# Will this change to a Trainium2 kernel pass its check?

The kernel runs 3 model parts in a row (vith, minicpm2, bitnet) on the 8 cores of one Trainium2 chip. It is written with Tile and Bass and kept as a source tree under src/, which a build step joins into one file. The check builds it, runs it in the instruction-level simulator with the race detector on, and compares the outputs with a reference. The source before the change passes.

## The change

~~~diff
--- a/src/bitnet/ffn.py
+++ b/src/bitnet/ffn.py
@@ -7,29 +7,34 @@
 from src.common.matmul import accumulate
 def tiles():
     return [(f * c.FF_P, min(c.FF_P, FF_OWN - f * c.FF_P)) for f in range(c.FF_TILES)]
-def parts():
-    return [(c.FF_P, slice(0, c.FF_TILES - 1)), (FF_LAST, slice(c.FF_TILES - 1, c.FF_TILES))]
-def product(k, w):
-    nc, h, acc = k.nc, k.buf("b_h2T"), k.bank("mm", (c.FF_P, c.FF_TILES, c.T))
-    for f, (at, n) in enumerate(tiles()):
-        accumulate(nc, acc[:n, f, :], [(k.buf(w)[:, m, at : at + n], h[:, m, :]) for m in range(c.TILES)])
+HALVES = (range(0, 2), range(2, c.FF_TILES))
+def product(k, w, half):
+    nc, h, acc = k.nc, k.buf("b_h2T"), k.bank("mm", (c.FF_P, len(half), c.T))
+    for i, f in enumerate(half):
+        at, n = tiles()[f]
+        accumulate(nc, acc[:n, i, :], [(k.buf(w)[:, m, at : at + n], h[:, m, :]) for m in range(c.TILES)])
     return acc
-def up(k):
-    nc, hid = k.nc, k.buf("b_hid")
-    a, b = (k.scratch((c.FF_P, c.FF_TILES, c.T), F32, "row32", 3) for _ in range(2))
-    gate = product(k, "b_wg")
-    out_proj.spread_rms(k)
-    factor = [(n, f, k.buf("b_rms")[:n, :].unsqueeze(1).broadcast_to([n, f.stop - f.start, c.T])) for n, f in parts()]
-    for n, f, r in factor:
-        nc.vector.scalar_tensor_tensor(a[:n, f, :], gate[:n, f, :], 0.0, r, ALU.max, ALU.mult)
-        nc.scalar.square(a[:n, f, :], a[:n, f, :])
-        nc.vector.tensor_mul(a[:n, f, :], a[:n, f, :], r)
-    rise = product(k, "b_wu")
-    for n, f, r in factor:
-        nc.vector.tensor_mul(hid[:n, f, :], a[:n, f, :], rise[:n, f, :])
-def send(k):
+def parts(half):
+    if half is HALVES[0]:
+        return [(c.FF_P, slice(0, 2), slice(0, 2))]
+    return [(n, slice(i, i + 1), slice(f, f + 1)) for i, (f, n) in enumerate(((2, c.FF_P), (3, FF_LAST)))]
+def up(k, half):
+    nc, hid, n_tiles = k.nc, k.buf("b_hid"), len(half)
+    a = k.scratch((c.FF_P, n_tiles, c.T), F32, "row32", 3)
+    gate = product(k, "b_wg", half)
+    if half is HALVES[0]:
+        out_proj.spread_rms(k)
+    factor = [(n, i, f, k.buf("b_rms")[:n, :].unsqueeze(1).broadcast_to([n, i.stop - i.start, c.T])) for n, i, f in parts(half)]
+    for n, i, f, r in factor:
+        nc.vector.scalar_tensor_tensor(a[:n, i, :], gate[:n, i, :], 0.0, r, ALU.max, ALU.mult)
+        nc.scalar.square(a[:n, i, :], a[:n, i, :])
+        nc.vector.tensor_mul(a[:n, i, :], a[:n, i, :], r)
+    rise = product(k, "b_wu", half)
+    for n, i, f, r in factor:
+        nc.vector.tensor_mul(hid[:n, f, :], a[:n, i, :], rise[:n, i, :])
+def send(k, half):
     moves, every = [], box(k, "A0", CORES, c.FF_TILES, c.T)
-    for n, f in parts():
+    for n, i, f in parts(half):
         flat = lambda t: t.rearrange("p f t -> p (f t)")
         out = every[:n, :, f, :].rearrange("p r f t -> p r (f t)")
         moves.append(gather(out, flat(k.buf("b_hid")[:n, f, :]), "R p f -> S p R f"))
--- a/src/common/down.py
+++ b/src/common/down.py
@@ -1,6 +1,5 @@
-from src.common.dims import BF16, CORES, P
+from src.common.dims import BANK_F32, BF16, CORES, P
 from src.common.matmul import accumulate, accumulate_last, fold
-PAIR = 2
 def plan(arena, cfg, g, first, last):
     arena.buf(f"{cfg.name}_hid{g.name}", (cfg.FF_P, cfg.FF_TILES - 1, g.tokens), BF16, first, last)
     arena.buf(f"{cfg.name}_last{g.name}", (cfg.FF_P, g.tokens), BF16, first, last)
@@ -9,13 +8,15 @@
     return k.buf(f"{cfg.name}_last{g.name}")[:] if last else k.buf(f"{cfg.name}_hid{g.name}")[:, f, :]
 def partial(k, name, moving, w, buffers, part):
     nc, (rows, tokens), n = k.nc, moving[0].shape, part.shape[2]
-    for a in range(0, n, PAIR):
-        bank, acc = k.banks.whole("mm", (P, PAIR, tokens))
-        out = part[:, :, a : a + PAIR, :].rearrange("p s m t -> p m s t")
+    step = BANK_F32 // tokens
+    for a in range(0, n, step):
+        tiles = min(step, n - a)
+        bank, acc = k.banks.whole("mm", (P, tiles, tokens))
+        out = part[:, :, a : a + tiles, :].rearrange("p s m t -> p m s t")
         moved = acc.rearrange("p m (s t) -> p m s t", s=CORES)
         def fill():
             groups = []
-            for m in range(PAIR):
+            for m in range(tiles):
                 cols = slice((a + m) * P, (a + m + 1) * P)
                 groups.append((acc[:, m, :], [(w[:rows, i, cols], x) for i, x in enumerate(moving)]))
             if not a:
@@ -23,12 +24,12 @@
             return [accumulate(nc, *g) for g in groups][-1]
         def move(on_dve):
             return nc.vector.tensor_copy(out, moved) if on_dve else nc.scalar.copy(out, moved)
-        k.pipeline.step(name, (bank, *buffers, part), fill, move)
+        k.pipeline.step(name, (bank, *buffers), fill, move)
         yield
 def project(k, cfg, g, w, w_tile, part):
     moving = [hidden(k, cfg, g, f) for f in range(cfg.FF_TILES)]
     buffers = [k.buf(f"{cfg.name}_{n}{g.name}") for n in ("hid", "last")]
-    yield from partial(k, "down", moving, w, (*buffers, w_tile), part)
+    yield from partial(k, "down", moving, w, (*buffers, w_tile, part), part[:])
 def folded(k, recv):
     tiles, mine = recv.shape[2], recv.shape[3]
     acc = k.bank("ac", (P, tiles, mine))
--- a/src/minicpm2/out_proj.py
+++ b/src/minicpm2/out_proj.py
@@ -4,21 +4,18 @@
 from src.common.residual import add_scaled
 from src.minicpm2.config import C as c
 from src.minicpm2.config import MIX_P, MIX_TILES
-def turn(k, g):
-    mix, out = k.buf(f"m_mix{g.name}"), k.buf(f"m_mixT{g.name}")
-    ps = k.bank("tr", (MIX_P, MIX_TILES, g.tokens), BF16)
-    for t in range(g.chunks):
-        for i in range(MIX_TILES):
-            k.nc.tensor.transpose(ps[:, i, t * P : (t + 1) * P], mix[:, t, i * MIX_P : (i + 1) * MIX_P], k.buf("ident")[:])
-    for i in range(MIX_TILES):
-        by_owner = out[:, i, :].rearrange("p (r t j) -> p t r j", r=CORES, j=OWN)
-        k.copy(by_owner, ps[:, i, :].rearrange("p (t r j) -> p t r j", r=CORES, j=OWN))
-def project(k, g):
-    turn(k, g)
+def project(k, g, t):
+    n = MIX_TILES
+    mix, mixT, w, part = (k.buf(x) for x in (f"m_mix{g.name}", f"m_mixT{t % 2}", "m_wo", "m_sum"))
+    ps = k.bank("tr", (MIX_P, n, P), BF16)
+    for i in range(n):
+        k.nc.tensor.transpose(ps[:, i, :], mix[:, t - g.first, i * MIX_P : (i + 1) * MIX_P], k.buf("ident")[:])
+    k.copy(mixT[:], ps)
     yield
-    mixT, w, part = k.buf(f"m_mixT{g.name}"), k.buf("m_wo"), k.buf("m_sum")
-    yield from down.partial(k, "out", [mixT[:, i, :] for i in range(MIX_TILES)], w, (mixT, w), part)
-    scatter_tiles(k, box(k, f"{g.name}1", CORES, c.TILES, g.mine), part[:])
+    rows = slice((t - g.first) * OWN, (t - g.first + 1) * OWN)
+    yield from down.partial(k, "out", [mixT[:, i, :] for i in range(n)], w, (mixT, w, part), part[:, :, :, rows])
+    if t == g.range[-1]:
+        scatter_tiles(k, box(k, f"{g.name}1", CORES, c.TILES, g.mine), part[:])
 def finish(k, g):
     acc = down.folded(k, box(k, f"{g.name}1", CORES, c.TILES, g.mine))
     add_scaled(k, k.buf(f"m_x1{g.name}")[:], acc, c.Y_SCALE, k.buf(f"m_x{g.name}")[:])
--- a/src/minicpm2/plan.py
+++ b/src/minicpm2/plan.py
@@ -23,7 +23,9 @@
     a.buf("m_sign", (P, 3), F32, "start", "v_attn")
     a.buf("m_wqkv", (P, c.TILES, Q + 2 * K), BF16, "v_qkv", "m_qkvB")
     a.buf("m_wo", (MIX_P, MIX_TILES, c.D), BF16, "v_qkv", "m_ffnA2")
-    a.buf("m_sum", (P, CORES, c.TILES, GROUPS[0].mine), BF16, "m_qkvB", "m_ffnA2")
+    for i in range(2):
+        a.buf(f"m_mixT{i}", (MIX_P, MIX_TILES, P), BF16, "m_qkvA", "m_ffnA2")
+    a.buf("m_sum", (P, CORES, c.TILES, GROUPS[0].mine), BF16, "m_qkvA", "m_ffnA2")
     a.buf("m_wgu", (P, 2, c.TILES, c.FF_TILES * c.FF_P), BF16, "v_out", "b_attn")
     a.buf("m_wdown", (c.FF_P, c.FF_TILES, c.D), BF16, "v_ffnA", "b_out")
     a.buf("m_qA", (P, c.T), BF16, "m_qkvA", "m_qkvB")
@@ -36,7 +38,6 @@
         a.buf(f"m_x{g.name}", (P, c.TILES, n), BF16, arrive, "b_out")
         a.buf(f"m_h{g.name}", (P, c.TILES, n), BF16, arrive, attn)
         a.buf(f"m_mix{g.name}", (P, g.chunks, c.COLS), BF16, attn, out)
-        a.buf(f"m_mixT{g.name}", (MIX_P, MIX_TILES, g.tokens), BF16, out, out)
         a.buf(f"m_x1{g.name}", (P, c.TILES, n), F32, out, leave)
         a.buf(f"m_h2{g.name}", (P, c.TILES, n), BF16, out, ffn)
         down.plan(a, c, g, *{"A": ("m_ffnA", "m_ffnA"), "B": ("m_ffnB2", "b_out")}[g.name])
--- a/src/schedule.py
+++ b/src/schedule.py
@@ -78,7 +78,7 @@
 WINDOWS = [
     900, *[430] * 7,
     *[350] * 3, *[300] * 4,
-    *[400] * 3, *[280] * 4, *[250] * 7,
+    *[400] * 3, *[280] * 4, *[350] * 5,
     800, *[500] * 3, 900, 900, *[500] * 4, 0,
 ]
 def load_later(k, stream):
@@ -86,16 +86,20 @@
     hidden, values, down = (lambda f=f: f(k, stream) for f in (m_plan.load_hidden, b_cache.load_values, b_plan.load_down))
     first, b = (hidden, issue(m_plan.DOWN_LOADS)), b_plan.LOADS
     stream.later(WINDOWS, *first, issue(b[:3]), values, issue(b[3:4]), issue(b[4:5]), issue(b[5:]), down)
+def warm(k, n):
+    for _ in range(n):
+        keep_warm(k, 1)
+        yield
 def vith_middle(k, stream):
     b_cache.load_keys(k, stream)
     stream.issue(m_plan.LOADS + m_plan.OUT_LOADS)
     load_later(k, stream)
-    run(weave(v_attention.run(k), *spread(v_ffn.fold_bias(k), 1)))
+    run(weave(v_attention.run(k), *spread(warm(k, 4), 1, times=4)))
     stream.window()
+    run(v_ffn.fold_bias(k))
     run(v_out_proj.project(k, A))
     run(weave(v_out_proj.normalize(k, A), *spread(v_out_proj.project(k, B), 1)))
-    warm = (call(keep_warm, k, 1) for _ in range(6))
-    run(weave(v_out_proj.normalize(k, B), *spread(chain(*warm), 1, times=3, count=2)))
+    run(weave(v_out_proj.normalize(k, B), *spread(warm(k, 8), 1, times=3, count=3)))
 def vith_to_minicpm2(k, stream):
     scale = m_qkv.scale_weights(k)
     run(weave(v_ffn.run(k, A), *spread(stream.windows(7), 2, times=7), *spread(scale, 1, times=6, count=2)))
@@ -105,34 +109,34 @@
     v_handover.finish(k, B)
     second = m_norm_in.run(k, B)
     run(limit(second, 1))
-    loads = stream.windows(4)
-    run(weave(m_attention.run(k, A), (1, second, 1), (2, second, 0), *spread(loads, 4, times=4)))
+    first = m_out_proj.project(k, A, 0)
+    script = [(1, second, 1), (2, second, 0), *spread(stream.windows(4), 4, times=4), *spread(first, 5, times=4)]
+    run(weave(m_attention.run(k, A), *spread(warm(k, 3), 2, times=3), *script))
 def minicpm2(k, stream):
-    run(m_out_proj.project(k, A))
-    run(weave(m_qkv.heads(k, B), *spread(stream.windows(3), 2, times=3)))
+    run(m_out_proj.project(k, A, 1))
+    run(weave(m_qkv.heads(k, B), *spread(stream.windows(3), 4, times=3)))
+    k.keys = b_cache.turn_keys(k)
+    run(limit(k.keys, 5))
     norms, ffn = m_out_proj.normalize(k, A), m_ffn.run(k, A)
     m_out_proj.finish(k, A)
     run(limit(norms, 1))
     script = [(1, norms, 1), (2, norms, 0), *spread(ffn, 3, times=6), *spread(stream.windows(4), 5, times=4)]
     run(weave(m_attention.run(k, B), *script))
-    loads, scale = stream.windows(7), b_qkv.scale_weights(k)
-    run(weave(ffn, *spread(loads, 1, times=6), *spread(scale, 1, times=7, count=3)))
-    run(loads, scale)
+    loads, scale = stream.windows(5), b_qkv.scale_weights(k)
+    run(weave(ffn, *spread(loads, 1, times=5), *spread(scale, 1, times=7, count=3)))
     m_ffn.send(k, A)
-    run(m_out_proj.project(k, B))
+    run(*(m_out_proj.project(k, B, t) for t in B.range), limit(k.keys, 6))
 def minicpm2_to_bitnet(k, stream):
     run(b_norm_in.run(k))
-    keys = b_cache.turn_keys(k)
     run(m_handover.turn_rows(k, A))
     b_norm_in.send_rows(k)
     m_out_proj.finish(k, B)
-    run(weave(m_out_proj.normalize(k, B), *spread(keys, 1, times=2, count=4)), keys)
-    run(stream.windows(1))
+    run(weave(m_out_proj.normalize(k, B), *spread(k.keys, 1, times=2, count=2)), stream.windows(1))
     b_norm_in.in_order(k)
     b_qkv.run(k)
     b_qkv.send(k)
     ffn = m_ffn.run(k, B)
-    run(weave(limit(ffn, 3), *spread(stream.windows(3), 1, times=3)))
+    run(weave(limit(ffn, 4), *spread(stream.windows(3), 2, times=3)))
     rows = chain(*(v_handover.turn_rows(k, g) for g in (A, B)))
     b_attention.turn_heads(k)
     gpsimd_behind(k, k.buf("b_cols")[:, 0, :])
@@ -140,20 +144,20 @@
     run(weave(b_attention.attend(k), *spread(stream.windows(2), 1, times=2)))
     b_attention.send(k)
     m_handover.store(k, A)
-    run(weave(limit(ffn, 5), *spread(stream.windows(4), 1, times=4)))
+    run(weave(limit(ffn, 3), *spread(stream.windows(4), 1, times=4)), rows)
+    v_handover.send_rows(k)
     b_out_proj.project(k)
     b_out_proj.send(k)
-    run(rows)
-    v_handover.send_rows(k)
+    v_handover.store(k)
     run(ffn)
     m_ffn.send(k, B)
-    v_handover.store(k)
 def bitnet(k, stream):
     b_out_proj.turn(k)
     run(stream.windows(1))
     b_out_proj.inverse_rms(k)
-    b_ffn.up(k)
-    b_ffn.send(k)
+    for half in b_ffn.HALVES:
+        b_ffn.up(k, half)
+        b_ffn.send(k, half)
     m_handover.finish(k, B)
     run(m_handover.turn_rows(k, B))
     m_handover.send_rows(k, B)
~~~

## Review

The diff changes the lifetime of m_sum, plans the new tiles m_mixT0 and m_mixT1 in place of m_mixTA and m_mixTB, and moves turn_keys, send and window calls in src/schedule.py. What order of phases and which WINDOWS does the old schedule have?

~~~text
$ cat -n src/schedule.py | sed -n '24,103p'
24	from src.minicpm2 import rope as m_rope
25	from src.minicpm2.config import C as M
26	from src.vith import attention as v_attention
27	from src.vith import ffn as v_ffn
28	from src.vith import handover as v_handover
29	from src.vith import norm_in as v_norm_in
30	from src.vith import out_proj as v_out_proj
31	from src.vith import plan as v_plan
32	from src.vith import qkv as v_qkv
33	from src.vith.config import C as V
34	PHASES = [
35	    "start", "v_qkv", "v_attn", "v_out", "v_ffnA", "v_ffnB",
36	    "m_qkvA", "m_qkvB", "m_ffnA", "m_ffnA2", "m_ffnB", "m_ffnB2", "b_qkv", "b_attn", "b_out", "b_ffn", "end",
37	]
38	DRAM = {"y0": (V.T, V.D), "y1": (M.T, M.D)}
39	SENDS = 25
40	def program(k, stack):
41	    stream, k.pipeline = Stream(k), Pipeline(k)
42	    vith_start(k, stream)
43	    k.wire = Wire(k, stack, SENDS, DRAM)
44	    vith_middle(k, stream)
45	    vith_to_minicpm2(k, stream)
46	    minicpm2(k, stream)
47	    minicpm2_to_bitnet(k, stream)
48	    bitnet(k, stream)
49	def vith_start(k, stream):
50	    pid = k.nc.gpsimd.partition_id()
51	    v_norm_in.load(k)
52	    v_norm_in.load_gains(k)
53	    stream.issue(v_plan.QKV_LOADS)
54	    v_norm_in.load_bias(k)
55	    vectors.load(k)
56	    m_rope.load(k)
57	    b_rope.load(k)
58	    b_out_proj.load_gain(k)
59	    stream.issue(v_plan.LOADS)
60	    v_plan.load_hidden(k, stream)
61	    consts.make(k)
62	    v_norm_in.load_own_rows(k, pid)
63	    stats = [v_norm_in.statistics(k, t) for t in A.range]
64	    for t, (low, r) in zip(A.range, stats):
65	        v_norm_in.apply(k, t, low, r)
66	    stats = [v_norm_in.statistics(k, t) for t in B.range[:1]]
67	    keep_warm(k, 12)
68	    v_norm_in.prepare(k)
69	    run(v_norm_in.turn(k, A, 1))
70	    stats += [v_norm_in.statistics(k, t) for t in B.range[1:]]
71	    for t, (low, r) in zip(B.range, stats):
72	        v_norm_in.apply(k, t, low, r)
73	    vectors.turn(k)
74	    v_qkv.prepare(k)
75	    run(weave(v_qkv.run(k, A), *spread(v_norm_in.turn(k, B, 0), 3, count=3)))
76	    small = chain(*(call(v_norm_in.turn_own_rows, k, g) for g in (A, B)), m_rope.make(k), call(b_rope.make, k))
77	    run(weave(v_qkv.run(k, B), *spread(small, 2)))
78	WINDOWS = [
79	    900, *[430] * 7,
80	    *[350] * 3, *[300] * 4,
81	    *[400] * 3, *[280] * 4, *[250] * 7,
82	    800, *[500] * 3, 900, 900, *[500] * 4, 0,
83	]
84	def load_later(k, stream):
85	    issue = lambda loads: lambda: stream.issue(loads)
86	    hidden, values, down = (lambda f=f: f(k, stream) for f in (m_plan.load_hidden, b_cache.load_values, b_plan.load_down))
87	    first, b = (hidden, issue(m_plan.DOWN_LOADS)), b_plan.LOADS
88	    stream.later(WINDOWS, *first, issue(b[:3]), values, issue(b[3:4]), issue(b[4:5]), issue(b[5:]), down)
89	def vith_middle(k, stream):
90	    b_cache.load_keys(k, stream)
91	    stream.issue(m_plan.LOADS + m_plan.OUT_LOADS)
92	    load_later(k, stream)
93	    run(weave(v_attention.run(k), *spread(v_ffn.fold_bias(k), 1)))
94	    stream.window()
95	    run(v_out_proj.project(k, A))
96	    run(weave(v_out_proj.normalize(k, A), *spread(v_out_proj.project(k, B), 1)))
97	    warm = (call(keep_warm, k, 1) for _ in range(6))
98	    run(weave(v_out_proj.normalize(k, B), *spread(chain(*warm), 1, times=3, count=2)))
99	def vith_to_minicpm2(k, stream):
100	    scale = m_qkv.scale_weights(k)
101	    run(weave(v_ffn.run(k, A), *spread(stream.windows(7), 2, times=7), *spread(scale, 1, times=6, count=2)))
102	    first = chain(call(v_handover.finish, k, A), m_norm_in.run(k, A))
103	    run(weave(v_ffn.run(k, B), (5, first, 2), (6, first, 1), (7, first, 0)))
~~~

PHASES at src/schedule.py:34-37 places m_qkvB two steps before m_ffnA2. The diff moves b_cache.turn_keys right after m_qkv.heads for B, without a change to a bitnet plan. Which tiles does turn_keys read and write, how many yields has it, and which load feeds it?

~~~text
$ cat -n src/bitnet/cache.py | sed -n '1,60p'
1	from src.bitnet.config import PAIRS, PAST
2	from src.common.dims import BF16, P
3	RUN = 4
4	PART = PAST // RUN
5	def load_keys(k, stream):
6	    tile = k.buf("b_kn")
7	    src = k.ins["bitnet_k_past"].rearrange("b h s e -> (b h s) e").rearrange("(g p i) e -> p g i e", p=P, i=RUN)
8	    stream.fill(tile, [(tile[:], src)])
9	def load_values(k, stream):
10	    tile = k.buf("b_vn")
11	    src = k.ins["bitnet_v_past"].rearrange("b h (c i) e -> i c (b h) e", i=RUN)
12	    stream.fill(tile, [(tile[i * PART : (i + 1) * PART, :, :], src[i]) for i in range(RUN)])
13	def turn_keys(k):
14	    kn, kT = k.buf("b_kn"), k.buf("b_kT")
15	    for g in range(PAIRS // RUN):
16	        ps = k.bank("sc", (P, RUN, P), BF16)
17	        for i in range(RUN):
18	            k.nc.tensor.transpose(ps[:, i, :], kn[:, g, i, :], k.buf("ident")[:])
19	        out = kT[:, g * RUN : (g + 1) * RUN, :].rearrange("e a (i c) -> e i a c", i=RUN)
20	        k.copy(out, ps.rearrange("e i (a c) -> e i a c", a=RUN))
21	        yield
~~~

PHASES at src/schedule.py:34-37 gives the order of lifetimes. From which phase to which phase is each b_ tile planned?

~~~text
$ cat -n src/bitnet/plan.py | sed -n '1,70p'
1	from src.bitnet.config import C as c
2	from src.bitnet.config import FF_LAST, FF_OWN, IN_TILES, KV, KV_OWN, PAIRS, PAST, Q_OWN, SEQ
3	from src.common.dims import BF16, CORES, F32, OWN, P
4	from src.common.stream import Load
5	ALL = ("core_a", "core_b", "hbm")
6	SHARDS = {f"bitnet_{n}": (None, ALL) for n in ("w_q", "w_k", "w_v", "w_o", "w_gate", "w_up", "w_down")}
7	SHARDS |= {f"bitnet_{n}": (ALL, None, None, None) for n in ("k_past", "v_past")}
8	SHARDS["bitnet_g_m"] = (ALL,)
9	VECTORS = [("bitnet_g_a", c.TILES, P)]
10	LOADS = [
11	    Load("b_wqkv", "bitnet_w_q", cols=(0, Q_OWN)),
12	    Load("b_wqkv", "bitnet_w_k", cols=(Q_OWN, Q_OWN + KV_OWN)),
13	    Load("b_wqkv", "bitnet_w_v", cols=(Q_OWN + KV_OWN, Q_OWN + 2 * KV_OWN)),
14	    Load("b_wo", "bitnet_w_o"),
15	    Load("b_wg", "bitnet_w_gate", "(p k) n -> p k n"),
16	    Load("b_wu", "bitnet_w_up", "(p k) n -> p k n"),
17	]
18	def plan(a):
19	    a.buf("b_kn", (P, PAIRS // 4, 4, c.HD), BF16, "v_qkv", "m_ffnB")
20	    a.buf("b_kT", (P, PAIRS, PAST), BF16, "m_ffnB", "b_attn")
21	    a.buf("b_vn", (PAST, PAIRS, c.HD), BF16, "m_qkvB", "b_attn")
22	    a.buf("b_wqkv", (P, c.TILES, Q_OWN + 2 * KV_OWN), BF16, "m_qkvA", "b_qkv")
23	    a.buf("b_wo", (P, c.TILES, Q_OWN), BF16, "m_ffnA", "b_out")
24	    a.buf("b_wg", (P, c.TILES, FF_OWN), BF16, "m_ffnB2", "b_ffn")
25	    a.buf("b_wu", (P, c.TILES, FF_OWN), BF16, "b_attn", "b_ffn")
26	    a.buf("b_wd", (c.FF_P, CORES, c.FF_TILES, Q_OWN), BF16, "b_attn", "end")
27	    a.buf("b_rope", (P, P), BF16, "start", "b_attn")
28	    a.buf("b_gm", (c.T, Q_OWN), BF16, "start", "b_out")
29	    a.buf("b_rms", (P, c.T), F32, "b_out", "b_ffn")
30	    a.buf("b_rms_diag", (c.T, c.T), F32, "b_out", "b_ffn")
31	    a.buf("b_cs_row", (2, P), BF16, "start", "v_attn")
32	    a.buf("b_cs", (P, 2), F32, "start", "v_attn")
33	    a.buf("b_h", (P, IN_TILES, OWN), BF16, "m_ffnB", "b_qkv")
34	    a.buf("b_hT", (P, IN_TILES, c.T), BF16, "m_ffnB", "b_qkv")
35	    a.buf("b_qkv", (c.T, Q_OWN + 2 * KV_OWN), BF16, "m_ffnB", "b_attn")
36	    a.buf("b_cols", (P, c.HEADS + 2 * KV, SEQ), BF16, "b_attn", "b_attn")
37	    a.buf("b_turned", (P, c.HEADS + KV, SEQ), BF16, "b_attn", "b_attn")
38	    a.buf("b_mix", (P, c.HEADS, SEQ), BF16, "b_attn", "b_out")
39	    a.buf("b_mixT", (P, c.HEADS, c.T), BF16, "b_out", "b_out")
40	    a.buf("b_x1", (c.T, Q_OWN), F32, "b_out", "end")
41	    a.buf("b_x1h", (c.T, Q_OWN), BF16, "b_out", "b_ffn")
42	    a.buf("b_ssq", (c.T, 1), F32, "b_out", "b_ffn")
43	    a.buf("b_h2T", (P, c.TILES, c.T), BF16, "b_out", "b_ffn")
44	    a.buf("b_hid", (c.FF_P, c.FF_TILES, c.T), BF16, "b_ffn", "end")
45	    a.buf("b_y2", (c.T, Q_OWN), BF16, "end", "end")
46	def load_down(k, stream):
47	    tile, full = k.buf("b_wd"), c.FF_P * (c.FF_TILES - 1)
48	    rows = k.ins["bitnet_w_down"].rearrange("(r l) n -> r l n", r=CORES)
49	    copies = [(tile[:, :, f, :], rows[:, f * c.FF_P : (f + 1) * c.FF_P, :].rearrange("r p n -> p r n")) for f in range(c.FF_TILES - 1)]
50	    copies.append((tile[:FF_LAST, :, c.FF_TILES - 1, :], rows[:, full:, :].rearrange("r p n -> p r n")))
51	    stream.fill(tile, copies)
~~~

src/bitnet/plan.py:20 plans b_kT only from m_ffnB, while the diff writes its pairs already after m_qkv.heads for B. b_kn at line 19 holds the source until m_ffnB. Where is the arena that places a.buf tiles, and does it pin offsets or compute them?

~~~text
$ grep -rnE 'class |def buf|def place|arena|def bank|def whole|def scratch|def (later|window|windows|fill|issue|step)\b|BANK_F32|b_kT|b_kn' src
src/main.py:5:from src.common.arena import Arena
src/main.py:13:    arena = Arena(schedule.PHASES)
src/main.py:14:    consts.plan(arena, schedule.PHASES[0], schedule.PHASES[-1])
src/main.py:15:    vectors.plan(arena, schedule.PHASES[0], schedule.PHASES[-1])
src/main.py:17:    exchange.plan(arena, schedule.PHASES[0], schedule.PHASES[-1])
src/main.py:18:    v_plan.plan(arena)
src/main.py:19:    m_plan.plan(arena)
src/main.py:20:    b_plan.plan(arena)
src/main.py:21:    arena.solve()
src/main.py:22:    return arena
src/main.py:24:    arena = make_plan()
src/main.py:26:        arena.open(stack.enter_context(tc.tile_pool(name="arena", bufs=1)))
src/main.py:30:        schedule.program(Kernel(tc, ins, outs, arena, banks, small), stack)
src/common/down.py:4:def plan(arena, cfg, g, first, last):
src/common/down.py:5:    arena.buf(f"{cfg.name}_hid{g.name}", (cfg.FF_P, cfg.FF_TILES - 1, g.tokens), BF16, first, last)
src/common/down.py:6:    arena.buf(f"{cfg.name}_last{g.name}", (cfg.FF_P, g.tokens), BF16, first, last)
src/common/down.py:16:        def fill():
src/common/output.py:5:    def place(t):
src/common/layer.py:3:class Layer:
src/common/arena.py:8:class Buffer:
src/common/arena.py:36:class Arena:
src/common/arena.py:40:    def buf(self, name, shape, dtype, first, last, over=""):
src/common/groups.py:4:class Group:
src/common/dims.py:12:BANK_F32 = 512
src/common/banks.py:2:from src.common.dims import BANK_F32, F32, P
src/common/banks.py:11:class Banks:
src/common/banks.py:19:    def whole(self, ring, shape, dtype=F32):
src/common/banks.py:23:        wide = BANK_F32 if dtype == F32 else 2 * BANK_F32
src/common/stream.py:7:class Load:
src/common/stream.py:13:class Stream:
src/common/stream.py:20:    def later(self, kbs, *loads):
src/common/stream.py:24:    def window(self, n=1):
src/common/stream.py:31:    def windows(self, times):
src/common/stream.py:35:    def fill(self, tile, copies):
src/common/stream.py:58:    def issue(self, loads):
src/common/consts.py:4:def plan(arena, first, last):
src/common/consts.py:5:    arena.buf("ident", (P, P), BF16, first, last)
src/common/consts.py:6:    arena.buf("ident32", (P, P), F32, first, last)
src/common/consts.py:7:    arena.buf("ones", (P, P), BF16, first, last)
src/common/consts.py:8:    arena.buf("ones32", (P, P), F32, first, last)
(72 lines in all)
~~~

The grep showed class Arena at src/common/arena.py:36, opened and solved from src/main.py:13-26, so offsets are computed. From m_sum's and m_mixT's new lifetimes and b_kT: how is an offset picked?

~~~text
$ cat -n src/common/arena.py | sed -n '1,80p'
1	import random
2	from dataclasses import dataclass
3	from src.common.dims import P, size
4	LIMIT = 184 * 1024
5	GRAIN = 64
6	ORDERS = 600
7	@dataclass
8	class Buffer:
9	    name: str
10	    shape: tuple
11	    dtype: object
12	    first: int
13	    last: int
14	    over: str = ""
15	    offset: int = -1
16	    held: int = -1
17	    @property
18	    def bytes(self):
19	        n = size(self.dtype)
20	        for d in self.shape[1:]:
21	            n *= d
22	        return -(-n // GRAIN) * GRAIN
23	    def meets(self, other):
24	        return self.first <= max(other.last, other.held) and other.first <= max(self.last, self.held)
25	def fit(order):
26	    done, offsets = [], {}
27	    for b in order:
28	        at = 0
29	        for o in sorted((o for o in done if o.meets(b)), key=lambda o: offsets[o.name]):
30	            if offsets[o.name] - at >= b.bytes:
31	                break
32	            at = max(at, offsets[o.name] + o.bytes)
33	        offsets[b.name] = at
34	        done.append(b)
35	    return offsets
36	class Arena:
37	    def __init__(self, stages):
38	        self.at = {s: i for i, s in enumerate(stages)}
39	        self.buffers, self.tiles, self.pool = {}, {}, None
40	    def buf(self, name, shape, dtype, first, last, over=""):
41	        assert name not in self.buffers and shape[0] <= P, name
42	        b = self.buffers[name] = Buffer(name, tuple(shape), dtype, self.at[first], self.at[last], over)
43	        if over:
44	            base = self.buffers[over]
45	            assert max(base.last, base.held) < b.first and b.bytes <= base.bytes, name
46	            base.held = b.last
47	    def solve(self):
48	        rng, best = random.Random(1), None
49	        for n in range(ORDERS):
50	            noise = {b.name: 1 + (0.6 * rng.random() if n else 0) for b in self.buffers.values()}
51	            order = sorted((b for b in self.buffers.values() if not b.over), key=lambda b: (-b.bytes * noise[b.name], b.first, b.name))
52	            offsets = fit(order)
53	            peak = max(offsets[b.name] + b.bytes for b in order)
54	            if best is None or peak < best[0]:
55	                best = (peak, offsets)
56	            if peak <= LIMIT:
57	                break
58	        self.peak = best[0]
59	        assert self.peak <= LIMIT, f"SBUF plan needs {self.peak} bytes"
60	        for b in self.buffers.values():
61	            b.offset = best[1][b.over or b.name]
62	    def open(self, pool):
63	        self.pool = pool
64	    def tile(self, name):
65	        if name not in self.tiles:
66	            b = self.buffers[name]
67	            self.tiles[name] = self.pool.tile(list(b.shape), b.dtype, name=name, tag=name, offset=b.offset)
68	        return self.tiles[name]
~~~

Which tiles of the minicpm2 plan that the diff edits end before m_ffnB, and with what sizes?

~~~text
$ cat -n src/minicpm2/plan.py | sed -n '1,62p'
1	from src.common import down
2	from src.common.dims import BF16, CHUNKS, CORES, F32, P
3	from src.common.groups import GROUPS
4	from src.common.stream import Load
5	from src.minicpm2.config import C as c
6	from src.minicpm2.config import K, MIX_P, MIX_TILES, Q, TURNED
7	ALL = ("core_a", "core_b", "hbm")
8	SHARDS = {f"minicpm2_{n}": (None, ALL) for n in ("w_q", "w_k", "w_v", "w_gate", "w_up")}
9	SHARDS |= {f"minicpm2_{n}": (ALL, None) for n in ("w_o", "w_down")}
10	VECTORS = [("minicpm2_g_a", c.TILES, P), ("minicpm2_g_m", c.TILES, P)]
11	LOADS = [
12	    Load("m_wqkv", "minicpm2_w_q", cols=(0, Q)),
13	    Load("m_wqkv", "minicpm2_w_k", cols=(Q, Q + K)),
14	    Load("m_wqkv", "minicpm2_w_v", cols=(Q + K, Q + 2 * K)),
15	]
16	OUT_LOADS = [Load("m_wo", "minicpm2_w_o", p=MIX_P)]
17	DOWN_LOADS = [Load("m_wdown", "minicpm2_w_down", p=c.FF_P)]
18	PHASES = {"A": ("v_ffnB", "m_qkvA", "m_qkvB", "m_ffnA", "m_ffnB"), "B": ("m_qkvA", "m_qkvB", "m_ffnA2", "b_attn", "b_out")}
19	def plan(a):
20	    a.buf("m_cs_rows", (P, 2, CHUNKS, TURNED), BF16, "start", "v_attn")
21	    a.buf("m_cs", (P, 2, 2, c.T), BF16, "start", "m_qkvB")
22	    a.buf("m_perm", (P, P), BF16, "start", "m_qkvB")
23	    a.buf("m_sign", (P, 3), F32, "start", "v_attn")
24	    a.buf("m_wqkv", (P, c.TILES, Q + 2 * K), BF16, "v_qkv", "m_qkvB")
25	    a.buf("m_wo", (MIX_P, MIX_TILES, c.D), BF16, "v_qkv", "m_ffnA2")
26	    a.buf("m_sum", (P, CORES, c.TILES, GROUPS[0].mine), BF16, "m_qkvB", "m_ffnA2")
27	    a.buf("m_wgu", (P, 2, c.TILES, c.FF_TILES * c.FF_P), BF16, "v_out", "b_attn")
28	    a.buf("m_wdown", (c.FF_P, c.FF_TILES, c.D), BF16, "v_ffnA", "b_out")
29	    a.buf("m_qA", (P, c.T), BF16, "m_qkvA", "m_qkvB")
30	    a.buf("m_qB", (c.HD, c.T), BF16, "m_qkvA", "m_qkvB")
31	    a.buf("m_kk", (P, c.T), BF16, "m_qkvA", "m_qkvB")
32	    a.buf("m_v", (P, CHUNKS, c.HD), BF16, "m_qkvA", "m_qkvB")
33	    a.buf("m_part", (P, CORES, c.TILES, GROUPS[0].mine), BF16, "m_ffnA", "b_out")
34	    for g in GROUPS:
35	        n, (arrive, attn, out, ffn, leave) = g.mine, PHASES[g.name]
36	        a.buf(f"m_x{g.name}", (P, c.TILES, n), BF16, arrive, "b_out")
37	        a.buf(f"m_h{g.name}", (P, c.TILES, n), BF16, arrive, attn)
38	        a.buf(f"m_mix{g.name}", (P, g.chunks, c.COLS), BF16, attn, out)
39	        a.buf(f"m_mixT{g.name}", (MIX_P, MIX_TILES, g.tokens), BF16, out, out)
40	        a.buf(f"m_x1{g.name}", (P, c.TILES, n), F32, out, leave)
41	        a.buf(f"m_h2{g.name}", (P, c.TILES, n), BF16, out, ffn)
42	        down.plan(a, c, g, *{"A": ("m_ffnA", "m_ffnA"), "B": ("m_ffnB2", "b_out")}[g.name])
43	        a.buf(f"m_y{g.name}", (P, c.TILES, n), BF16, leave, "b_ffn")
44	        a.buf(f"m_rows{g.name}", (n, c.D + (1024 if g is GROUPS[0] else 0)), BF16, leave, "b_ffn")
45	def load_hidden(k, stream):
46	    tile = k.buf("m_wgu")
47	    copies = [(tile[:, i], k.ins[n].rearrange("(k p) n -> p k n", p=P)) for i, n in enumerate(("minicpm2_w_gate", "minicpm2_w_up"))]
48	    stream.fill(tile, copies)
~~~

Arena first tries the order of decreasing size, then orders with the sizes scaled by random factors, at computed offsets, and each tile carries its own tag and offset. Tiles alive in m_qkvB or m_ffnA but not from m_ffnB on may share b_kT's bytes. From the diff's counts: what are MIX_P and the other sizes of minicpm2, and where does SENDS show?

~~~text
$ grep -rnE '^(PAIRS|PAST|Q|K|KV|SEQ|FF|TURNED|CORES|OWN|MIX|P|CHUNKS|GROUPS|A|B|IN_TILES|Q_OWN|KV_OWN|HEADS|[A-Z_, ]+) = |^def (spread|weave|limit|run|call)|^ +(D|T|HD|FF|HEADS|FF_P|FF_TILES|TILES|COLS)\b.*=|SENDS|sends' src
src/minicpm2/config.py:2:C = Layer("minicpm2", T=512, D=1536, HEADS=3, HD=64, FF_P=120, FF_TILES=4, EPS=1e-6, SCALE=0.125, Y_SCALE=0.194)
src/minicpm2/config.py:3:TURNED = 32
src/minicpm2/config.py:4:Q, K = C.COLS, C.HD
src/minicpm2/config.py:5:IN_TILES = 10
src/minicpm2/config.py:6:MIX_P, MIX_TILES = 96, Q // 96
src/minicpm2/norm_in.py:6:def run(k, g):
src/minicpm2/plan.py:7:ALL = ("core_a", "core_b", "hbm")
src/minicpm2/plan.py:8:SHARDS = {f"minicpm2_{n}": (None, ALL) for n in ("w_q", "w_k", "w_v", "w_gate", "w_up")}
src/minicpm2/plan.py:10:VECTORS = [("minicpm2_g_a", c.TILES, P), ("minicpm2_g_m", c.TILES, P)]
src/minicpm2/plan.py:11:LOADS = [
src/minicpm2/plan.py:16:OUT_LOADS = [Load("m_wo", "minicpm2_w_o", p=MIX_P)]
src/minicpm2/plan.py:17:DOWN_LOADS = [Load("m_wdown", "minicpm2_w_down", p=c.FF_P)]
src/minicpm2/plan.py:18:PHASES = {"A": ("v_ffnB", "m_qkvA", "m_qkvB", "m_ffnA", "m_ffnB"), "B": ("m_qkvA", "m_qkvB", "m_ffnA2", "b_attn", "b_out")}
src/minicpm2/attention.py:8:def run(k, g):
src/minicpm2/ffn.py:27:def run(k, g):
src/schedule.py:34:PHASES = [
src/schedule.py:38:DRAM = {"y0": (V.T, V.D), "y1": (M.T, M.D)}
src/schedule.py:39:SENDS = 25
src/schedule.py:43:    k.wire = Wire(k, stack, SENDS, DRAM)
src/schedule.py:78:WINDOWS = [
src/common/down.py:3:PAIR = 2
src/common/arena.py:4:LIMIT = 184 * 1024
src/common/arena.py:5:GRAIN = 64
src/common/arena.py:6:ORDERS = 600
src/common/groups.py:20:A, B = Group("A", 0, 2), Group("B", 2, 2)
src/common/groups.py:21:GROUPS = (A, B)
src/common/dims.py:2:P = 128
src/common/dims.py:3:CORES = 8
src/common/dims.py:4:WORLD = [list(range(CORES))]
src/common/dims.py:7:ALU = mybir.AluOpType
src/common/dims.py:8:ACT = mybir.ActivationFunctionType
src/common/dims.py:9:AX = mybir.AxisListType
src/common/dims.py:10:CHUNKS = 4
src/common/dims.py:11:OWN = 16
src/common/banks.py:3:RINGS = {
src/common/stream.py:3:RING = 8
src/common/stream.py:4:FULL = (RING, 512 * 1024)
src/common/stream.py:5:WINDOW = (6, 160 * 1024)
src/common/weave.py:1:def run(*stages):
src/common/weave.py:8:def call(f, *args):
(92 lines in all)
~~~

The grep gave minicpm2's T, D, MIX_P and Group sizes, and located run at src/common/weave.py:1; SENDS shows at src/schedule.py:39 and 43, with the list cut before any check. b_kT is allocated when turn_keys starts. How does the Tile pool treat a tile with a fixed offset that overlaps one still read later?

~~~text
$ grep -rnE 'overlap|offset=|released|release.*tile|tile.*release|use.after' lib/concourse/tile.py
(library or docs, not printed)
~~~

b_kT's bytes need the numbers behind src/bitnet/plan.py:20-28, and the diff's counts 5, 6 and 4 for k.keys need PAIRS. src/bitnet/cache.py:1 imports PAIRS and PAST from src.bitnet.config: what values have they, and is PAIRS // RUN equal to 15?

~~~text
$ cat -n src/bitnet/config.py | sed -n '1,40p'
1	from src.common.dims import CORES
2	from src.common.layer import Layer
3	C = Layer("bitnet", T=96, D=2560, HEADS=20, HD=128, FF_P=128, FF_TILES=4, EPS=1e-6, SCALE=0.088388348)
4	IN_TILES = 12
5	KV = 5
6	GROUP = C.HEADS // KV
7	SEQ = C.T // CORES
8	PAST = 128
9	PAIRS = SEQ * KV
10	Q_OWN, KV_OWN = C.D // CORES, KV * C.HD // CORES
11	FF_OWN = 3456 // CORES
12	FF_LAST = FF_OWN - 3 * C.FF_P
13	SENDERS = C.T // 16
~~~

PAIRS is SEQ * KV = 12 * 5 = 60, so 15 groups, and the diff's 5 + 6 + 2 * 2 = 15 covers them. b_kT takes 60 * 128 * 2 = 15360 bytes per partition. The lib/concourse/tile.py hits, lines 78 to 2735, did not show the fate of overlapping tiles. Does the Tile documentation say what happens to an older tile at an overlapping offset?

~~~text
$ grep -rnE 'offset=|overlapp|same bytes|released' docs
(library or docs, not printed)
~~~

The place that fit gives b_kT depends on the other large tiles, and src/main.py:18 plans the vith ones through v_plan. Which vith tiles, with which sizes and lifetimes, compete for the low offsets?

~~~text
$ cat -n src/vith/plan.py | sed -n '1,75p'
1	from src.common import down
2	from src.common.dims import BF16, CHUNKS, CORES, F32, P
3	from src.common.groups import GROUPS
4	from src.common.stream import Load
5	from src.vith.config import C as c
6	ALL = ("core_a", "core_b", "hbm")
7	SHARDS = {f"vith_{n}": (None, ALL) for n in ("w_q", "w_k", "w_v", "w_up")}
8	SHARDS |= {f"vith_{n}": (ALL,) for n in ("b_q", "b_k", "b_v", "b_up")}
9	SHARDS["vith_w_down"] = (ALL, None)
10	VECTORS = [
11	    ("vith_b_q", c.HEADS, c.HD),
12	    ("vith_b_k", c.HEADS, c.HD),
13	    ("vith_b_o", c.TILES, P),
14	    ("vith_g_m", c.TILES, P),
15	    ("vith_b_m", c.TILES, P),
16	    ("vith_b_up", c.FF_TILES, P),
17	    ("vith_b_down", c.TILES, P),
18	]
19	QKV_LOADS = [
20	    Load("v_wk", "vith_w_k", "(p k) n -> p k n"),
21	    Load("v_wq", "vith_w_q", "(p k) n -> p k n"),
22	    Load("v_wv", "vith_w_v", "(p k) n -> p k n"),
23	]
24	LOADS = [
25	    Load("v_wo", "vith_w_o", "(p k) n -> p k n"),
26	]
27	def plan(a):
28	    a.buf("v_x", (P, CHUNKS, c.D), BF16, "start", "v_qkv")
29	    a.buf("v_h", (P, CHUNKS, c.D), BF16, "start", "v_qkv")
30	    a.buf("v_hT", (P, c.TILES, c.T), BF16, "start", "v_qkv")
31	    a.buf("v_gb", (P, 2, c.TILES), BF16, "start", "v_qkv")
32	    a.buf("v_gb32", (P, 2, c.TILES), F32, "start", "v_qkv")
33	    a.buf("v_bq", (P, c.HEADS), F32, "start", "v_qkv")
34	    a.buf("v_bup", (P, c.FF_TILES), F32, "v_qkv", "v_ffnB")
35	    a.buf("v_bv", (1, c.COLS), BF16, "start", "v_qkv")
36	    for w in ("v_wq", "v_wk", "v_wv"):
37	        a.buf(w, (P, c.TILES, c.COLS), BF16, "start", "v_qkv")
38	    a.buf("v_wo", (P, c.TILES, c.D), BF16, "start", "v_out")
39	    a.buf("v_hidden", (P, 2, c.FF_TILES * c.D), BF16, "start", "v_ffnB")
40	    a.buf("v_qT", (c.HD, c.HEADS, c.T), BF16, "v_qkv", "v_attn")
41	    a.buf("v_kT", (c.HD, c.HEADS, c.T), BF16, "v_qkv", "v_attn")
42	    a.buf("v_v", (P, CHUNKS, c.COLS), BF16, "v_qkv", "v_attn")
43	    a.buf("v_part", (P, CORES, c.TILES, GROUPS[0].mine), BF16, "v_ffnA", "m_qkvA")
44	    for g in GROUPS:
45	        n, ffn, after = g.mine, f"v_ffn{g.name}", {"A": "v_ffnB", "B": "m_qkvA"}[g.name]
46	        a.buf(f"v_xs{g.name}", (n, c.D), BF16, "start", "v_attn")
47	        a.buf(f"v_x{g.name}", (P, c.TILES, n), F32, "start", "v_out")
48	        a.buf(f"v_mix{g.name}", (P, g.chunks, c.COLS), BF16, "v_attn", "v_out")
49	        a.buf(f"v_mixT{g.name}", (P, c.TILES, n), BF16, "v_out", "v_out")
50	        a.buf(f"v_x1{g.name}", (P, c.TILES, n), F32, "v_out", after)
51	        a.buf(f"v_h2{g.name}", (P, c.TILES, n), BF16, "v_out", ffn)
52	        down.plan(a, c, g, ffn, ffn)
53	        a.buf(f"v_rows{g.name}", (n, c.D), BF16, "b_out", "b_ffn")
54	def w_up(k):
55	    return k.buf("v_hidden")[:, 0, :].rearrange("p (k n) -> p k n", k=c.TILES)
56	def w_down(k):
57	    return k.buf("v_hidden")[:, 1, :].rearrange("p (k n) -> p k n", k=c.FF_TILES)
58	def load_hidden(k, stream):
59	    pairs = ((w_up(k), "vith_w_up"), (w_down(k), "vith_w_down"))
60	    stream.fill(k.buf("v_hidden"), [(w, k.ins[n].rearrange("(k p) n -> p k n", p=P)) for w, n in pairs])
~~~

docs/trainium-docs/programming-models/02-tile.md:48 and 62 pointed to the rules for overlapping tiles: a first write waits on tiles written earlier. By size, b_kT (15360 bytes per partition) is placed before m_wo (2 * 1536 * 2 = 6144 per partition), and the two do not meet in Buffer.meets (phases 10 to 13 and 1 to 9). What follows when an old tile is read after a new overlapping one is written?

~~~text
$ cat -n docs/trainium-docs/programming-models/02-tile.md | sed -n '44,66p'
(library or docs, not printed)
~~~

The page says that a tile's first write waits for the last use of tiles written earlier on its bytes. That decides the outcome if b_kT shares bytes with a tile still needed after the early turn. Exact offsets of the whole plan were not computed. Does the check stop in a cycle of waits?

## Verdict

1. The diff runs five groups of b_cache.turn_keys directly after m_qkv.heads for B, before m_attention for B and both out projections of B. src/bitnet/plan.py:20 still plans b_kT from m_ffnB to b_attn. Before the change turn_keys ran after m_out_proj.project for B.
2. Buffer.meets and fit (src/common/arena.py:23-35) may give b_kT the bytes of tiles ending by m_ffnA2: m_wo and m_sum (src/minicpm2/plan.py:25-26), or m_qA, m_qB, m_kk, m_v (29-32), which end at m_qkvB. b_kT has 60 * 128 * 2 = 15360 bytes and sorts before m_wo with 2 * 1536 * 2 = 6144, so an overlap is likely; the complete offsets are open.
3. The first write of b_kT must wait for the last use of older tiles on its bytes. Those uses now come later in program order. The copy at src/bitnet/cache.py:20 thus waits for later work, while that work likely waits behind this copy on its engine or for its sc bank: a cycle.
4. The keys' counts close: 5 + 6 + 2 * 2 = 15 = 60 // 4. The window budget closes: 7 * 250 = 5 * 350.
5. Open: SENDS = 25 against the second b_ffn.send, box A0 reuse, the order in weave, the pipeline's buffers and peak memory with m_sum and m_mixT from m_qkvA. The lifetime of b_kT weighs most: deadlock.

Forecast: deadlock.

## The check

~~~text
tile_stack_vith_minicpm2_bitnet.py: 49 modules, 1762 lines
E   concourse.bass_interp.DeadlockException: Deadlock detected!
E   Tile sc_2210 (needed by I-2211, InstMatmult from src/bitnet/cache.py:18) is waiting for a slot of tag 'sc' (without tag= or offset=, a tile's tag is its name) of pool 'psum_sc' (bufs=3); all of that tag's slots are held by sc_2192, sc_2198, sc_2204.
E   Tile b_kT_2191 (needed by I-2203, InstTensorCopy from src/common/kernel.py:19) is waiting for a slot of tag 'b_kT' (without tag= or offset=, a tile's tag is its name) of pool 'arena' (bufs=1); live tiles on the bytes of that tag's free slots: m_kk_1718, m_mixT0_1956, m_mixT1_2035, m_qA_1824, m_qB_1823, m_sum_1957, m_v_1821.
E   If the tiles on a line above must be live at the same time, raise bufs= for their tag or give some of them another tag.
E   If tiles on the same bytes must be live at the same time, give one of them other bytes, for example with offset= or a larger ring window.
Core 0 deadlocked waiting for tile slot sc_2210 (space=PSUM, bytes=262144, tag=Some("sc_psum_sc_104")) in I-2211
Core 0 deadlocked waiting for tile slot b_kT_2191 (space=SB, bytes=1966080, tag=Some("b_kT_arena_95")) in I-2203
Core 0 deadlocked waiting for tile slot b_kT_2191 (space=SB, bytes=1966080, tag=Some("b_kT_arena_95")) in I-2197
(cores stuck: [0]; every core's waits and its program are in check.log)
1 failed
~~~

## Finding the cause

The answer is yes: Tile's scheduler stops at the build, with b_kT waiting for the bytes of m_kk, m_v, m_qA, m_qB, m_sum, m_mixT0 and m_mixT1. All of them end by m_ffnA2 in src/minicpm2/plan.py, while b_kT starts at m_ffnB. Is an earlier first phase for b_kT enough, and does the arena still hold all tiles?

The copy of turn_keys (src/bitnet/cache.py:20) needs b_kT, whose bytes are still held by m_kk, m_v, m_qA, m_qB, m_sum, m_mixT0 and m_mixT1; all three slots of tag sc are held too, so the transpose at line 18 waits as well. The new run(limit(k.keys, 5)) in minicpm2 of src/schedule.py comes after m_qkv.heads for B but before m_attention for B and the out projections of B. src/bitnet/plan.py:20 still starts b_kT at m_ffnB, so Buffer.meets in src/common/arena.py:23-24 treats it as disjoint from tiles ending at m_qkvB or m_ffnA2. The early move of the keys set it off; the patch starts the lifetime at m_qkvB.

~~~diff
--- a/src/bitnet/plan.py
+++ b/src/bitnet/plan.py
@@ -17,7 +17,7 @@
 ]
 def plan(a):
     a.buf("b_kn", (P, PAIRS // 4, 4, c.HD), BF16, "v_qkv", "m_ffnB")
-    a.buf("b_kT", (P, PAIRS, PAST), BF16, "m_ffnB", "b_attn")
+    a.buf("b_kT", (P, PAIRS, PAST), BF16, "m_qkvB", "b_attn")
     a.buf("b_vn", (PAST, PAIRS, c.HD), BF16, "m_qkvB", "b_attn")
     a.buf("b_wqkv", (P, c.TILES, Q_OWN + 2 * KV_OWN), BF16, "m_qkvA", "b_qkv")
     a.buf("b_wo", (P, c.TILES, Q_OWN), BF16, "m_ffnA", "b_out")
~~~

The arena gives b_kT bytes apart from each tile live in m_qkvB to m_ffnA2, so the slot cycle of sc and b_kT should go away and the build should end. The plan likely still fits in 184 * 1024 bytes per partition, and the check likely passes; the peak and the second bitnet send remain unproved by lines read.

~~~text
tile_stack_vith_minicpm2_bitnet.py: 49 modules, 1762 lines
Relative error of output 0 in the simulator: 3.502e-03
Relative error of output 1 in the simulator: 3.964e-03
Relative error of output 2 in the simulator: 6.576e-03
1 passed
~~~

## Why

The change runs five groups of turn_keys in minicpm2 of src/schedule.py before m_attention and the out projections for B, while src/bitnet/plan.py:20 still starts b_kT at m_ffnB. Buffer.meets in src/common/arena.py compares planned phases, so b_kT could share bytes with tiles planned to end earlier. Tile's scheduler stopped at the build: b_kT waited for bytes on which m_kk, m_v, m_qA, m_qB, m_sum, m_mixT0 and m_mixT1 were live, and an InstMatmult from src/bitnet/cache.py:18 waited for an sc slot. With only the first phase of b_kT changed to m_qkvB, the check passed. The runs do not isolate which wait held back each of those tiles.

In these runs, b_kT written ahead of its planned first phase, with tiles still live on its bytes, ended in deadlock; a planned lifetime that covered its first write held.

Read before the verdict: src/schedule.py:24-103, src/bitnet/cache.py:1-60, src/bitnet/plan.py:1-70, src/common/arena.py:1-80, src/minicpm2/plan.py:1-62, src/bitnet/config.py:1-40, src/vith/plan.py:1-75, docs/trainium-docs/programming-models/02-tile.md:44-66.
